# Will this change to a Trainium2 kernel pass its check?

The kernel runs 3 model parts in a row (wan, longf, mobilellm) on the 8 cores of one Trainium2 chip. It is written with Tile and Bass and kept as a source tree under src/, which a build step joins into one file. The check builds it, runs it in the instruction-level simulator with the race detector on, and compares the outputs with a reference. The source before the change passes.

## The change

~~~diff
--- a/src/common/columns.py
+++ b/src/common/columns.py
@@ -3,7 +3,7 @@
 from src.common.transpose import flip
 class Columns:
     def __init__(self):
-        self.of, self.staged = {}, {}
+        self.of, self.staged, self.tiles = {}, {}, {}
     def load(self, k, name, vectors, more=(), queue=None):
         nc = k.nc
         rows = sum(v[2] for v in vectors)
@@ -18,7 +18,7 @@
                     moves.append((stage[at + first:at + first + full, :], src[0:full * P].rearrange("(n p) -> n p", p=P) if rest else src.rearrange("(n p) -> n p", p=P)))
                 if rest:
                     moves.append((stage[at + first + full:at + first + full + 1, 0:rest], src[full * P:full * P + rest].unsqueeze(0)))
-            self.of[vec] = out[:, at:at + n]
+            self.of[vec], self.tiles[vec] = out[:, at:at + n], out
             at += n
         k.stream.group(name, moves + [m[:2] for m in more], [stage] + [m[2] for m in more], queue)
         self.staged[name] = stage, out, rows
@@ -29,6 +29,8 @@
         k.nc.vector.tensor_copy(out[:], turned[:, 0:rows])
     def __getitem__(self, name):
         return self.of[name]
+    def tile(self, name):
+        return self.tiles[name]
     def one(self, name, i):
         return self.of[name][:, i:i + 1]
 
--- /dev/null
+++ b/src/common/section.py
@@ -0,0 +1,45 @@
+from collections import Counter
+from types import SimpleNamespace
+from src.common.matmul import accumulate
+ENGINES = ("scalar", "vector")
+class Step:
+    def __init__(self, bank, groups, evacuate):
+        self.bank, self.groups, self.evacuate = bank, groups, evacuate
+class Semaphores:
+    BANKS = 4
+    def __init__(self, k):
+        name = lambda *parts: k.tc.alloc_semaphore("_".join(map(str, parts)))
+        self.sets = [{b: (name("filled", s, b), {e: name("drained", s, b, e) for e in ENGINES}) for b in range(self.BANKS)} for s in range(2)]
+        self.turn = 0
+    def next(self):
+        self.turn ^= 1
+        return self.sets[self.turn]
+def run(k, name, banks, steps, reads, writes):
+    sems, filled, drained = k.sections.next(), Counter(), Counter()
+    for s in steps:
+        filled[s.bank] += 1
+        drained.update((s.bank, e) for e in s.evacuate)
+    done = {(sems[b][0], n): [*reads, banks[b]] for b, n in filled.items()}
+    done |= {(sems[b][1][e], n): [*reads, *writes, banks[b]] for (b, e), n in drained.items()}
+    fills, drains = Counter(), Counter()
+    with k.tc.tile_critical(name=name, done=done):
+        whole = SimpleNamespace(ins=k.tc.active_crit_inst)
+        for s in steps:
+            is_filled, is_drained = sems[s.bank]
+            for e in ENGINES:
+                if drains[s.bank, e]:
+                    k.nc.tensor.wait_ge(is_drained[e], drains[s.bank, e])
+            for out, pairs in s.groups:
+                last = accumulate(k, out, pairs)
+            last.then_inc(is_filled, 1)
+            fills[s.bank] += 1
+            turn = is_filled, fills[s.bank]
+            for e, functions in s.evacuate.items():
+                getattr(k.nc, e).wait_ge(*turn)
+                for f in functions:
+                    end = f()
+                end.then_inc(is_drained[e], 1)
+                drains[s.bank, e] += 1
+                turn = is_drained[e], drains[s.bank, e]
+    return whole
+
--- a/src/common/stream.py
+++ b/src/common/stream.py
@@ -8,6 +8,8 @@
         self.n, self.tiles = -(-rows // P), {}
     def needs(self):
         return [Need(f"{self.name}.{lo}", 2 * self.n * width, stage, self.last) for lo, width, stage in self.cuts]
+    def over(self, lo=0, hi=1 << 30):
+        return [self.tiles[first] for first, width, _ in self.cuts if first < hi and lo < first + width]
     def at(self, j, lo, width):
         first, _, _ = next(c for c in self.cuts if c[0] <= lo and lo + width <= c[0] + c[1])
         return self.tiles[first][0:min(P, self.rows - P * j), j, lo - first:lo - first + width]
--- a/src/schedule.py
+++ b/src/schedule.py
@@ -6,6 +6,7 @@
 from src.common.later import Later
 from src.common.output import LastStore, Store
 from src.common.rank import Rank
+from src.common.section import Semaphores
 from src.common.stream import Stream
 from src.longf import config as longf_config
 from src.longf import layer as longf_layer
@@ -29,6 +30,7 @@
         psum = stack.enter_context(k.tc.psum_pool(name="banks", bufs=1))
         k.arena, k.banks, k.rank, k.columns = Arena(sbuf, needs(), STAGES, ROOM), Banks(psum), Rank(), Columns()
         k.stream = Stream(k, wan_plan.weights(k) + longf_plan.weights(k) + mobilellm_plan.weights(k))
+        k.sections = Semaphores(k)
         k.consts = Consts(k)
         later = Later()
         y = wan_layer.run(k, k.stream.at, later)
--- a/src/wan/ffn.py
+++ b/src/wan/ffn.py
@@ -1,4 +1,4 @@
-from src.common import evacuate
+from src.common import evacuate, section
 from src.common.exchange import swap_pair
 from src.common.kernel import ACT, ALU, F32, P
 from src.common.matmul import accumulate
@@ -15,13 +15,14 @@
             evacuate.affine(k, both[:, 0, i, :], c[:, i, :], scale[:, i:i + 1], shift[:, i:i + 1], act=i % 4 != 3)
     return both, swap_pair(k, both[:, 1], both[:, 0])
 def up(k, both):
-    hid, w = k.tile("w_hid", [P, UNITS, 256]), k.stream["w_w_up"]
-    for u in range(UNITS):
-        n, acc = units(u), k.banks.mm()
-        for sides in ((0, 1), (1, 2)) if u < 4 else ((0, 2),):
-            out = acc[0:n, sides[0] * 128:sides[1] * 128]
-            accumulate(k, out, [(w.at(j, u * 128, n), both[:, sides[0]:sides[1], j, :]) for j in range(K)])
-        last = k.nc.scalar.activation(hid[0:n, u, :], acc[0:n, 0:256], ACT.Gelu_apprx_tanh, bias=k.columns["b_up"][0:n, u:u + 1])
+    nc, hid, w, banks = k.nc, k.tile("w_hid", [P, UNITS, 256]), k.stream["w_w_up"], [k.banks.mm(), k.banks.mm()]
+    def step(u):
+        n, acc = units(u), banks[u % 2]
+        sides = ((0, 1), (1, 2)) if u < 4 else ((0, 2),)
+        groups = [(acc[0:n, a * 128:b * 128], [(w.at(j, u * 128, n), both[:, a:b, j, :]) for j in range(K)]) for a, b in sides]
+        gelu = lambda: nc.scalar.activation(hid[0:n, u, :], acc[0:n, 0:256], ACT.Gelu_apprx_tanh, bias=k.columns["b_up"][0:n, u:u + 1])
+        return section.Step(u % 2, groups, {"scalar": [gelu]})
+    last = section.run(k, "w_up", banks, [step(u) for u in range(UNITS)], [both, k.columns.tile("b_up"), *w.over()], [hid])
     load_log_exp(k, last)
     return hid
 class Down:
@@ -33,14 +34,15 @@
         self.project(0, 6)
         self.in0 = self.swap(0)
     def project(self, first, n):
-        k, w, part = self.k, self.k.stream["w_w_down"], self.sent[first // self.FIRST]
-        for m in range(first, first + n, 2):
-            acc, two = k.banks.mm(), min(2, first + n - m)
-            for i in range(two):
-                accumulate(k, acc[:, i * 256:i * 256 + 256], [(w.at(u, (m + i) * 128, 128), self.hid[0:units(u), u, :]) for u in range(UNITS)])
-            halves, at = acc[:, 0:two * 256].rearrange("p (i t) -> p i t", i=two), m % self.FIRST
-            k.nc.scalar.copy(part[:, at:at + two, :], halves[:, :, 128:256])
-            k.nc.vector.tensor_copy(self.ff[:, m:m + two, :], halves[:, :, 0:128])
+        k, w, part, banks = self.k, self.k.stream["w_w_down"], self.sent[first // self.FIRST], [self.k.banks.mm() for _ in range(2)]
+        def step(m):
+            acc, two, at = banks[m // 2 % 2], min(2, first + n - m), m % self.FIRST
+            groups = [(acc[:, i * 256:i * 256 + 256], [(w.at(u, (m + i) * 128, 128), self.hid[0:units(u), u, :]) for u in range(UNITS)]) for i in range(two)]
+            halves = acc[:, 0:two * 256].rearrange("p (i t) -> p i t", i=two)
+            theirs = lambda: k.nc.scalar.copy(part[:, at:at + two, :], halves[:, :, 128:256])
+            ours = lambda: k.nc.vector.tensor_copy(self.ff[:, m:m + two, :], halves[:, :, 0:128])
+            return section.Step(m // 2 % 2, groups, {"scalar": [theirs], "vector": [ours]})
+        section.run(k, f"w_down{first}", banks, [step(m) for m in range(first, first + n, 2)], [self.hid, *w.over(first * 128, (first + n) * 128)], [part, self.ff])
     def swap(self, i):
         theirs = self.k.tile(f"w_part_in{i}", [P, self.FIRST, 128])
         swap_pair(self.k, theirs[:], self.sent[i][:])
~~~

## Review

The diff makes the w_up and w_down loops of src/wan/ffn.py each use two fixed results of k.banks.mm() inside a manual critical section. Which tiles, loads and swaps surround these loops in the file before the change?

~~~text
$ cat -n src/wan/ffn.py | sed -n '1,80p'
1	from src.common import evacuate
2	from src.common.exchange import swap_pair
3	from src.common.kernel import ACT, ALU, F32, P
4	from src.common.matmul import accumulate
5	from src.common.norm import layer_norm_columns
6	from src.common.tables import load_log_exp
7	from src.wan.config import D, EPS, K, UNITS, units
8	def normed(k, x2, low, shift, scale):
9	    nc, both = k.nc, k.tile("w_h2", [P, 2, K, 128])
10	    c, rstd = layer_norm_columns(k, "w_n2", x2[:], low, K, D, EPS, 128)
11	    for m in range(0, K, 4):
12	        part = c[:, m:m + 4, :]
13	        nc.vector.tensor_tensor(part, part, rstd[:].unsqueeze(1).to_broadcast([P, 4, 128]), ALU.mult)
14	        for i in range(m, m + 4):
15	            evacuate.affine(k, both[:, 0, i, :], c[:, i, :], scale[:, i:i + 1], shift[:, i:i + 1], act=i % 4 != 3)
16	    return both, swap_pair(k, both[:, 1], both[:, 0])
17	def up(k, both):
18	    hid, w = k.tile("w_hid", [P, UNITS, 256]), k.stream["w_w_up"]
19	    for u in range(UNITS):
20	        n, acc = units(u), k.banks.mm()
21	        for sides in ((0, 1), (1, 2)) if u < 4 else ((0, 2),):
22	            out = acc[0:n, sides[0] * 128:sides[1] * 128]
23	            accumulate(k, out, [(w.at(j, u * 128, n), both[:, sides[0]:sides[1], j, :]) for j in range(K)])
24	        last = k.nc.scalar.activation(hid[0:n, u, :], acc[0:n, 0:256], ACT.Gelu_apprx_tanh, bias=k.columns["b_up"][0:n, u:u + 1])
25	    load_log_exp(k, last)
26	    return hid
27	class Down:
28	    FIRST = 6
29	    def __init__(self, k, hid, x2, gate):
30	        self.k, self.hid, self.gate, self.x2 = k, hid, gate, x2
31	        self.ff, self.rows = k.tile("w_ff", [P, K, 128], F32), k.tile("w_yT", [P, K, 128])
32	        self.sent = [k.tile(f"w_part{i}", [P, self.FIRST, 128]) for i in range(2)]
33	        self.project(0, 6)
34	        self.in0 = self.swap(0)
35	    def project(self, first, n):
36	        k, w, part = self.k, self.k.stream["w_w_down"], self.sent[first // self.FIRST]
37	        for m in range(first, first + n, 2):
38	            acc, two = k.banks.mm(), min(2, first + n - m)
39	            for i in range(two):
40	                accumulate(k, acc[:, i * 256:i * 256 + 256], [(w.at(u, (m + i) * 128, 128), self.hid[0:units(u), u, :]) for u in range(UNITS)])
41	            halves, at = acc[:, 0:two * 256].rearrange("p (i t) -> p i t", i=two), m % self.FIRST
42	            k.nc.scalar.copy(part[:, at:at + two, :], halves[:, :, 128:256])
43	            k.nc.vector.tensor_copy(self.ff[:, m:m + two, :], halves[:, :, 0:128])
44	    def swap(self, i):
45	        theirs = self.k.tile(f"w_part_in{i}", [P, self.FIRST, 128])
46	        swap_pair(self.k, theirs[:], self.sent[i][:])
47	        return theirs
48	    def handed(self):
49	        k, ff, y = self.k, self.ff, self.k.tile("w_y", [P, 8, self.FIRST, 16])
50	        groups = lambda t: t[:, m, :].rearrange("p (g s) -> p g s", s=16)
51	        k.nc.vector.tensor_tensor(ff[:, 0:self.FIRST, :], ff[:, 0:self.FIRST, :], self.in0[:], ALU.add)
52	        for m in range(self.FIRST):
53	            k.nc.vector.scalar_tensor_tensor(y[:, :, m, :], groups(ff), self.gate[:, m:m + 1], groups(self.x2), ALU.mult, ALU.add)
54	        self.y = y
55	        return y
56	    def swap_rest(self):
57	        self.in1 = self.swap(1)
58	    def tiles(self):
59	        k, ff, rows, n = self.k, self.ff, self.rows, self.FIRST
60	        k.nc.scalar.copy(rows[:, 0:n, :].rearrange("p m (g s) -> p m g s", s=16), self.y[:].rearrange("p g m s -> p m g s"))
61	        k.nc.vector.tensor_tensor(ff[:, n:K, :], ff[:, n:K, :], self.in1[:], ALU.add)
62	        for m in range(n, K):
63	            k.nc.vector.scalar_tensor_tensor(rows[:, m, :], ff[:, m, :], self.gate[:, m:m + 1], self.x2[:, m, :], ALU.mult, ALU.add)
64	        return [rows[:, m, :] for m in range(K)]
~~~

src/wan/ffn.py showed that each unit took its own k.banks.mm() at line 20 and each step of up to two column blocks took one at line 38, with Tile ordering reads and writes, and that the peer half both[:, 1] comes from swap_pair at line 16. Where are mm, accumulate, swap_pair, critical sections, banks and semaphores defined or used in the source?

~~~text
$ grep -rnE 'def (mm|accumulate|swap_pair|load_log_exp|wide|units)|tile_critical|alloc_semaphore|banks\.[a-z]+\(|then_inc|wait_ge|Down\(|active_crit|\.project\(' src
src/wan/norm1.py:21:            turned = k.banks.flip()
src/wan/norm1.py:32:        turned = k.banks.flip()
src/wan/cross.py:15:    sums = k.banks.flip(F32)
src/wan/cross.py:28:        acc = self.k.banks.wide()
src/wan/cross.py:39:        acc = self.k.banks.mm()
src/wan/config.py:11:def units(u):
src/wan/layer.py:76:    return ffn.Down(k, hid, x2, gate2)
src/wan/kvq.py:10:        acc = k.banks.mm()
src/wan/kvq.py:16:        rot = k.banks.flip(F32)
src/wan/kvq.py:32:    kr, sums = k.tile("w_kr", [P, 3, 512]), k.banks.wide()
src/wan/kvq.py:42:    rk, acc = k.tile("w_rk", [P, 640], F32), k.banks.wide()
src/wan/kvq.py:50:        acc = k.banks.mm()
src/wan/kvq.py:62:    q, sums = k.tile("w_q", [P, 3, 512]), k.banks.wide()
src/wan/kvq.py:69:    (rows, arrived), rq, acc = sums, k.tile("w_rq", [P, 4], F32), k.banks.flip(F32)
src/wan/memory.py:11:        turned = k.banks.flip()
src/wan/memory.py:20:    acc = k.banks.mm()
src/wan/memory.py:27:    sums = k.banks.flip(F32)
src/wan/memory.py:32:    pay, acc = k.tile("w_mem_pay", [P, 768]), k.banks.mm()
src/wan/attention.py:10:        acc, j = self.k.banks.wide(), self.job
src/wan/attention.py:24:        acc, at = self.k.banks.mm(), slice(self.i * 128, self.i * 128 + 128)
src/wan/begin.py:27:        turned, t = k.banks.flip(), k.tile("w_" + name, [P, 512])
src/wan/ffn.py:20:        n, acc = units(u), k.banks.mm()
src/wan/ffn.py:33:        self.project(0, 6)
src/wan/ffn.py:38:            acc, two = k.banks.mm(), min(2, first + n - m)
src/wan/attn_out.py:6:        acc = k.banks.mm()
src/wan/attn_out.py:16:        wide, mm = k.banks.wide(), k.banks.mm()
src/wan/modulation.py:8:    rows, out, turned = k.tile("w_cond_rows", [K, P]), k.tile("w_silu", [P, K]), k.banks.flip()
src/wan/modulation.py:14:    acc, weights = k.banks.wide(), k.stream[name]
src/wan/modulation.py:24:    turned, out = k.banks.flip(F32), k.tile(name, [P, 8, n], F32)
src/mobilellm/tail.py:7:    acc = k.banks.wide()
src/mobilellm/tail.py:22:        acc, act = k.banks.mm(), k.tile("m_act", [P, 4 * T], F32, bufs=2)
src/mobilellm/attention.py:12:        k, job, acc = self.k, self.job, self.k.banks.wide()
src/mobilellm/attention.py:34:        self.acc = [k.banks.mm(), k.banks.mm()]
src/mobilellm/begin.py:15:        four, t, turned = k.tile("m_angle_four", [T, 4, 32]), k.tile("m_" + name, [P, T]), k.banks.flip()
src/mobilellm/qkv.py:30:    acc = k.banks.wide()
src/mobilellm/qkv.py:35:    rot, flat = k.banks.wide(), qk[:].rearrange("p m t -> p (m t)")
src/mobilellm/qkv.py:48:    acc = k.banks.mm()
src/common/norm.py:25:    sums = k.banks.mm()[:, 0:tokens]
src/common/norm.py:39:    sums = k.banks.mm()[:, 0:tokens]
src/common/output.py:13:            m, turned = min(8, n - lo), k.banks.flip()
(61 lines in all)
~~~

The grep listed k.banks.mm() callers such as src/common/norm.py:25 and src/wan/ffn.py:38, but its first 40 of 61 lines did not reach the definitions. The name k.banks comes from Banks(psum) in the diff's src/schedule.py hunk. How many slots does mm have in src/common/banks.py, and can two live results of mm be distinct banks?

~~~text
$ cat -n src/common/banks.py | sed -n '1,40p'
1	from src.common.kernel import BF16, F32, P
2	class Banks:
3	    def __init__(self, pool):
4	        self.pool = pool
5	    def wide(self):
6	        return self.pool.tile([P, 1024], F32, name="wide", tag="wide", bufs=2)
7	    def mm(self):
8	        return self.pool.tile([P, 512], F32, name="mm", tag="mm", bufs=2)
9	    def flip(self, dtype=BF16):
10	        return self.pool.tile([P, 1024 if dtype == BF16 else 512], dtype, name="flip", tag="flip", bufs=2)
~~~

The earlier grep listed no tile_critical use in its printed lines, and the diff's src/common/section.py opens one with done and named semaphores. Where do the libraries define tile_critical, done, alloc_semaphore and active_crit_inst?

~~~text
$ grep -rnE 'tile_critical|alloc_semaphore|active_crit_inst|done: |CriticalSection' lib/concourse
(library or docs, not printed)
~~~

src/common/banks.py:8 gives mm two slots, so a section's two banks can be distinct but fill the tag. The lib grep pointed to lib/concourse/tile_rust.pyi:734 and 849-854. What does tile_critical promise about done, entry waits and counts?

~~~text
$ cat -n lib/concourse/tile_rust.pyi | sed -n '845,924p'
(library or docs, not printed)
~~~

Those stub lines gave the signature of tile_critical with done but no promise. The diff passes done a map from semaphore and count to tiles. Which documentation lines define done, the clearing of section semaphores and their reuse?

~~~text
$ grep -rnE 'done=|`done`|tile_critical.*(clear|wait|reset|semaphore)|alloc_semaphore|two sections|cleared' docs
(library or docs, not printed)
~~~

The grep pointed to docs/trainium-docs/programming-models/02-tile.md:118-173, whose line 147 says listed counts start at the section's entry and may be shared. Which rules there govern the waits at entry, the order of body instructions, and reuse of one semaphore by later sections?

~~~text
$ cat -n docs/trainium-docs/programming-models/02-tile.md | sed -n '116,175p'
(library or docs, not printed)
~~~

02-tile.md:147-161 showed that a listed count is carried across sections, that an increment waits for the previous section's total, and that body instructions wait for earlier tensor work. The diff passes whole to load_log_exp and uses accumulate, k.tile and both. Where are these defined, and where does project run a second time?

~~~text
$ grep -rnE 'def (accumulate|load_log_exp|swap_pair|tile|needs)\b|load_log_exp\(|\bproject\(|swap_rest|handed\(|"b_up"|add_manual_dep|w_w_(up|down)|w_hid|w_h2|w_part|w_ff|alloc_semaphore|UNITS =|^K\b|D,? .*=' src
src/wan/cross.py:14:    project(k, k.stream["w_w_cq"], x, use)
src/wan/config.py:1:D, HALF, TOKENS, HEADS, GROUP, MEM = 1536, 512, 128, 12, 384, 128
src/wan/config.py:2:K, EPS, SCALE = D // 128, 1e-6, 0.088388348
src/wan/config.py:3:HIDDEN, UNITS = 2240, 18
src/wan/layer.py:5:def project(k, enter):
src/wan/layer.py:41:    attention, arrived, xT, sent, share = project(k, enter)
src/wan/plan.py:7:def needs():
src/wan/plan.py:34:         Need("w_h2", 4 * D, "w_norm2", "w_up"),
src/wan/plan.py:35:         Need("w_hid", 2 * UNITS * 256, "w_up", "l_qkv"), *(Need(f"w_part{i}", 1536, "w_down", "l_attn") for i in range(2)), *(Need(f"w_part_in{i}", 1536, "w_down", "l_attn") for i in range(2)),
src/wan/plan.py:36:         Need("w_ff", 4 * D, "w_down", "l_attn"), Need("w_y", D, "w_down", "l_attn"), Need("w_yT", 2 * D, "w_down", "m_out"), Need("w_yn", 2 * D, "l_attn", "m_end")]
src/wan/plan.py:51:            Weight("w_w_up", D, [(0, 640, "w_out"), (640, 640, "w_out"), (1280, 960, "w_cq")], "w_up", source("up")),
src/wan/plan.py:52:            Weight("w_w_down", 2240, even(D, ["w_cq", "w_cq", "w_up", "w_up"]), "l_qkv", source("down"))]
src/wan/begin.py:16:    k.columns.load(k, "w_vec1", [whole("b_o"), cq, whole("b_co"), whole("b_down"), ("b_up", [(ins["wan_b_up"][:], 0, 18)], 18)])
src/wan/ffn.py:9:    nc, both = k.nc, k.tile("w_h2", [P, 2, K, 128])
src/wan/ffn.py:18:    hid, w = k.tile("w_hid", [P, UNITS, 256]), k.stream["w_w_up"]
src/wan/ffn.py:24:        last = k.nc.scalar.activation(hid[0:n, u, :], acc[0:n, 0:256], ACT.Gelu_apprx_tanh, bias=k.columns["b_up"][0:n, u:u + 1])
src/wan/ffn.py:25:    load_log_exp(k, last)
src/wan/ffn.py:31:        self.ff, self.rows = k.tile("w_ff", [P, K, 128], F32), k.tile("w_yT", [P, K, 128])
src/wan/ffn.py:32:        self.sent = [k.tile(f"w_part{i}", [P, self.FIRST, 128]) for i in range(2)]
src/wan/ffn.py:33:        self.project(0, 6)
src/wan/ffn.py:35:    def project(self, first, n):
src/wan/ffn.py:36:        k, w, part = self.k, self.k.stream["w_w_down"], self.sent[first // self.FIRST]
src/wan/ffn.py:45:        theirs = self.k.tile(f"w_part_in{i}", [P, self.FIRST, 128])
src/wan/ffn.py:48:    def handed(self):
src/wan/ffn.py:56:    def swap_rest(self):
src/wan/attn_out.py:4:def project(k, weights, x, use):
src/wan/attn_out.py:45:    project(k, k.stream["w_w_co"], mix, use)
src/wan/modulation.py:11:    load_log_exp(k, k.nc.scalar.activation(out[:], turned[:, 0:K], ACT.Silu))
src/mobilellm/config.py:1:D, T, TOKENS, HEADS, GROUPS, LANES, HIDDEN, EPS, SCALE = 1152, 64, 512, 18, 6, 64, 1536, 1e-6, 0.125
src/mobilellm/config.py:2:K, U = D // 128, HIDDEN // 128
src/mobilellm/tail.py:6:def project(k, weights, x):
src/mobilellm/tail.py:13:    acc = project(k, k.stream["m_w_o"], mix)
src/mobilellm/tail.py:33:    acc = project(k, k.stream["m_w_down"], hid[:, :, 1, :])
src/mobilellm/tail.py:36:    acc = project(k, k.stream["m_w_down"], hid[:, :, 0, :])
src/mobilellm/plan.py:5:def needs():
src/schedule.py:23:def needs():
src/schedule.py:35:        x = longf_qkv.take(k, y.handed())
src/common/arena.py:47:    def tile(self, name, shape, dtype, bufs=1):
src/common/stream.py:9:    def needs(self):
src/common/stream.py:22:        self.ring = [k.tc.alloc_semaphore(f"stream{i}") for i in range(RING)]
(59 lines in all)
~~~

The grep gave src/wan/config.py:1-3 (12 column blocks, 18 units) and the w_w_up and w_w_down cuts in src/wan/plan.py:51-52, and showed stream semaphores at src/common/stream.py:22, but not the definition of load_log_exp or a second call of Down.project. How are the streamed weight tiles loaded and ordered?

~~~text
$ cat -n src/common/stream.py | sed -n '1,70p'
1	from concourse import mybir
2	from src.common.arena import Need
3	from src.common.kernel import BF16, P
4	RING, PIECE = 16, 3072
5	class Weight:
6	    def __init__(self, name, rows, cuts, last, source, run=99):
7	        self.name, self.rows, self.cuts, self.last, self.source, self.run = name, rows, cuts, last, source, run
8	        self.n, self.tiles = -(-rows // P), {}
9	    def needs(self):
10	        return [Need(f"{self.name}.{lo}", 2 * self.n * width, stage, self.last) for lo, width, stage in self.cuts]
11	    def at(self, j, lo, width):
12	        first, _, _ = next(c for c in self.cuts if c[0] <= lo and lo + width <= c[0] + c[1])
13	        return self.tiles[first][0:min(P, self.rows - P * j), j, lo - first:lo - first + width]
14	def even(columns, stages):
15	    width = columns // len(stages)
16	    assert width * len(stages) == columns
17	    return [(i * width, width, s) for i, s in enumerate(stages)]
18	class Stream:
19	    def __init__(self, k, weights):
20	        self.k, self.weights, self.count = k, {w.name: w for w in weights}, 0
21	        self.after = None
22	        self.ring = [k.tc.alloc_semaphore(f"stream{i}") for i in range(RING)]
23	    def at(self, stage, after=None):
24	        self.after = after
25	        for w in self.weights.values():
26	            for lo, width, when in w.cuts:
27	                if when == stage:
28	                    self._load(w, lo, width)
29	    def _load(self, w, lo, width):
30	        tile = w.tiles[lo] = self.k.tile(f"{w.name}.{lo}", [P, w.n, width], BF16)
31	        step, full = min(w.run, max(1, round(PIECE / (2 * width)))), w.rows // P
32	        pieces = [(tile[:, j:min(j + step, full), :], w.source(j, min(step, full - j), lo, width)) for j in range(0, full, step)]
33	        if w.rows % P:
34	            pieces.append((tile[0:w.rows % P, full:full + 1, :], w.source(full, 1, lo, width)))
35	        self.group(f"{w.name}.{lo}", [(out, src.rearrange("(k p) n -> p k n", p=out.shape[0])) for out, src in pieces], [tile])
36	    def group(self, name, moves, tiles, queue=None):
37	        sem = self.ring[self.count % RING]
38	        self.count += 1
39	        with self.k.tc.tile_critical(name=name, done={(sem, 16 * len(moves)): tiles}):
40	            if self.after is not None:
41	                info = mybir.DependencyInfo(mybir.DependencyClass.Sync, mybir.DependencyReason.DATA)
42	                self.k.tc.add_manual_dep(self.k.tc.active_crit_inst, self.after.ins.name, info, reason="the stream rests beside an exchange")
43	            for out, src in moves:
44	                (queue or self.k.nc.sync).dma_start(out=out, in_=src).then_inc(sem, 16)
45	    def __getitem__(self, name):
46	        return self.weights[name]
47	def plain(ap):
48	    return lambda j, n, lo, width: ap[j * P:min((j + n) * P, ap.shape[0]), lo:lo + width]
~~~

src/common/stream.py:30-44 showed each weight tile loaded in a listed section on one of 16 ring semaphores taken in turn, with the tile listed in done, so waits on w.over() tiles are Tile's. ffn.py:6 imports load_log_exp from src/common/tables.py. What does it do with the whole-section object that up now passes?

~~~text
$ cat -n src/common/tables.py | sed -n '1,50p'
1	LOG_EXP = "natural_log_exp_and_others"
2	def load_log_exp(k, after):
3	    with k.tc.issue_after(after.ins):
4	        k.log_exp = k.nc.scalar.preload_act_table_set(LOG_EXP)
~~~

stream.py:30 and ffn.py:18 take tiles from k.tile, and the grep pointed to src/common/arena.py:47. Does the arena place tiles by pool, with releases that wait for their users?

~~~text
$ cat -n src/common/arena.py | sed -n '1,75p'
1	import math
2	import random
3	from concourse import mybir
4	ALIGN = 32
5	class Need:
6	    def __init__(self, name, size, first, last):
7	        self.name, self.size, self.first, self.last = name, -(-size // ALIGN) * ALIGN, first, last
8	def _fit(needs, at, room, top):
9	    placed, offsets = [], {}
10	    for n in needs:
11	        a, b = at[n.first], at[n.last]
12	        busy = sorted((o, o + m.size) for o, m in placed if at[m.first] <= b and a <= at[m.last])
13	        holes, spot = [], 0
14	        for lo, hi in busy + [(room, room)]:
15	            if spot + n.size <= lo:
16	                holes.append((spot, lo))
17	            spot = max(spot, hi)
18	        if not holes:
19	            return None, n
20	        spot = holes[-1][1] - n.size if n.name in top else holes[0][0]
21	        placed.append((spot, n))
22	        offsets[n.name] = spot
23	    return offsets, None
24	def pack(needs, stages, room, tries=3000):
25	    at = {s: i for i, s in enumerate(stages)}
26	    assert len({n.name for n in needs}) == len(needs), sorted(n.name for n in needs)
27	    for i, s in enumerate(stages):
28	        live = sum(n.size for n in needs if at[n.first] <= i <= at[n.last])
29	        assert live <= room, f"{s}: {live} of {room} bytes, largest {[(n.name, n.size) for n in sorted(needs, key=lambda n: -n.size) if at[n.first] <= i <= at[n.last]][:12]}"
30	    stuck = {}
31	    for seed in range(tries):
32	        rng = random.Random(seed)
33	        span = {n.name: at[n.last] - at[n.first] + 1 for n in needs}
34	        weight = {n.name: n.size * (rng.uniform(0.3, 1.7) * span[n.name] ** rng.choice((0, 0.3, 0.6)) if seed else 1.0) for n in needs}
35	        top = {n.name for n in needs if seed % 3 and (span[n.name] > 3 if seed % 3 == 1 else rng.random() < 0.3)}
36	        for name in stuck:
37	            weight[name] *= rng.uniform(0.8, 1 + stuck[name])
38	        offsets, missing = _fit(sorted(needs, key=lambda n: (-weight[n.name], at[n.first], n.name)), at, room, top)
39	        if offsets:
40	            return offsets
41	        stuck[missing.name] = min(stuck.get(missing.name, 0) + 0.2, 4)
42	    raise AssertionError(f"no packing found: {stuck}")
43	class Arena:
44	    def __init__(self, pool, needs, stages, room):
45	        self.pool, self.sizes = pool, {n.name: n.size for n in needs}
46	        self.offsets = pack(needs, stages, room)
47	    def tile(self, name, shape, dtype, bufs=1):
48	        each = math.prod(shape[1:]) * mybir.dt.size(dtype)
49	        each = -(-each // ALIGN) * ALIGN
50	        assert bufs * each <= self.sizes[name], f"{name}: {bufs} x {each} bytes, planned {self.sizes[name]}"
51	        return self.pool.tile(shape, dtype, name=name, tag=name, bufs=bufs, offset=self.offsets[name])
~~~

The tables.py result showed issue_after(after.ins) ahead of the table load; arena.py:47-51 showed pool tiles at one fixed offset per name, with bufs slots, and no release call there. That issue_after takes a section, and that bank slots wait, stays likely. section.py in the diff calls then_inc on the result of accumulate: what does src/common/matmul.py return?

~~~text
$ cat -n src/common/matmul.py | sed -n '1,40p'
1	def accumulate(k, out, pairs):
2	    pairs = list(pairs)
3	    for i, (a, b) in enumerate(pairs):
4	        last = k.nc.tensor.matmul(out, lhsT=a, rhs=b, start=i == 0, stop=i == len(pairs) - 1)
5	    return last
6	def spread(ap, shape):
7	    while len(ap.shape) < len(shape):
8	        ap = ap.unsqueeze(len(ap.shape))
9	    return ap.to_broadcast(shape)
~~~

src/common/matmul.py:4-5 answered the question: accumulate returns its last matmul, so the filled increment follows a complete group. The hazards of bank reuse, carried counts, missing done tiles and weight cuts are closed by lines read; issue_after on a section, the semaphore budget and the second project caller stay open. Does the changed kernel pass?

## Verdict

1. The change puts the w_up and w_down loops into done= sections with two mm banks each. Before, Tile ordered each matmul and evacuation; now section.py does so inside the body.
2. Bank reuse: banks.py:8 gives mm two slots. A refill makes PE wait for the bank's earlier scalar count, and in w_down also for its vector count. Scalar waits for filled, and vector waits for scalar's count, so no read loses its wait. matmul.py:4-5 returns the last matmul, which carries the increment.
3. Counts: each semaphore has one incrementing engine. An increment past a waited value needs PE's next fill of that bank, which waits for each drain of its earlier fill. w_up totals nine per bank over 18 units; w_down0 gives banks 0, 1, 0. Later sections reuse a set; 02-tile.md:147 and 157 add the entry count and hold increments until the earlier total.
4. Outside the body: done lists both, b_up, hid, part, ff, the banks and the weights. stream.py:14-17 and plan.py:52 give cuts of 384 columns, so over(0, 768) covers the two read cuts, and over(768, 1536) would cover the others.
5. Open: load_log_exp (tables.py:3) receives the section's instruction; whether issue_after accepts it was not read, and it likely does. The semaphore budget for 24 names, the second project call and the swap at ffn.py:16 as a cause of deadlock were not traced to their ends.
6. The heaviest risk, bank reuse, comes out ordered; the kernel likely passes.

Forecast: passes.

## The check

~~~text
tile_stack_wan_longf_mobilellm.py: 47 modules, 1640 lines
Relative error of output 0 in the simulator: 2.211e-03
Relative error of output 1 in the simulator: 4.345e-03
Relative error of output 2 in the simulator: 5.199e-03
1 passed
~~~

## What the pass rests on

The check printed 1 passed, with relative errors of at most 5.199e-03. Bank reuse was judged the heaviest risk, since a section has two banks for up to 18 fills. Does the run fail once PE refills a bank without waiting for its drained counts?

The PE wait on is_drained in src/common/section.py keeps the matmuls of a step off a bank until scalar, and in w_down also vector, have read the previous result in it. Tile adds no waits between instructions of a section's body, so without this wait step 2 of w_up may write bank 0 while the Gelu of step 0 still reads it. The race detector should report the unordered PSUM accesses of PE and the scalar engine as a data race; the done counts still reach their totals, so no deadlock is due.

~~~diff
--- a/src/common/section.py
+++ b/src/common/section.py
@@ -26,9 +26,6 @@
         whole = SimpleNamespace(ins=k.tc.active_crit_inst)
         for s in steps:
             is_filled, is_drained = sems[s.bank]
-            for e in ENGINES:
-                if drains[s.bank, e]:
-                    k.nc.tensor.wait_ge(is_drained[e], drains[s.bank, e])
             for out, pairs in s.groups:
                 last = accumulate(k, out, pairs)
             last.then_inc(is_filled, 1)
~~~

The build should accept the kernel, and the simulator should stop with RaceCondition on an mm bank of the w_up section, between a PE matmul and the scalar Gelu two steps earlier. A SemaphoreRace on filled is less likely.

~~~text
tile_stack_wan_longf_mobilellm.py: 47 modules, 1637 lines
E   concourse.bass_interp.WorkerRaceCondition: Worker process crashed during simulation: 3 (exit code 1), 4 (exit code 1), 6 (exit code 1)
E   Worker 3 raised bass_rust.PsumBankConflict: PSUM bank conflict (core 2): PE WRITE(mm_3168) and the earlier Activation READ(mm_3168) both use PSUM bank 6, partitions 0-31, and nothing orders them: the earlier instruction is Activation instruction #110 and engine PE is only synchronized with Activation instructions through #109. Two engines may not access one 2048-byte PSUM bank within the same 32-partition quadrant at the same time, reads included and whether or not their bytes overlap (here partitions 0-127 on Activation and 0-127 on PE): the bank is one single-ported RAM per partition and the hardware does not arbitrate. On trn2 the NEFF runs to completion and NRT reports TRAINIUM_NC_ERROR_TYPE_PSUM_COLLISION (NRT_EXEC_COMPLETED_WITH_ERR, code 1004), a colliding read can return corrupted data and a colliding Activation or DVE write is mostly dropped; measured for every pairing of a PE write, an Activation read or write and a DVE read or write in one block, clean across quadrants and across banks. Order the two with a semaphore wait, or put them on different banks. (neuron-cc's s
E   Prior Instruction I-3197 : ACT Activation wait:S[filled_1_0]>=1 out=[dt.bfloat16@w_hid_3167_set:[[4608, 128], [1, 256]]] in=[dt.float32@mm_3168_set:[[512, 128], [1, 256]], dt.float32@w_vec1_1224_set+48:[[66, 128], [1, 1]], 1, 0] func=ActivationFunctionType.Gelu_apprx_tanh  update:S[drained_1_0_scalar]++1 layer=timed_kernel
E   Current Instruction I-3224 :  PE Matmult out=[dt.float32@mm_3168_set:[[512, 128], [1, 128]]] in=[dt.bfloat16@w_h2_2915_set:[[3072, 128], [1, 128]], dt.bfloat16@w_w_up.0_2284_set+256:[[7680, 128], [1, 128]]] start_tensor_calc=True stop_tensor_calc=False tile_size=(128, 128) tile_position=(0, 0)  layer=timed_kernel
E   Prior READ AP: PhysicalAccessPattern(ap=[[512, 128], [1, 256]], offset=0, dtype=dt.float32, dynamic_ap_info=None, memref='mm_3168', memsetref='mm_3168_set', shape_register=None, bass_ap=None)
E   Current WRITE AP: PhysicalAccessPattern(ap=[[512, 128], [1, 128]], offset=0, dtype=dt.float32, dynamic_ap_info=None, memref='mm_3168', memsetref='mm_3168_set', shape_register=None, bass_ap=None)
E   Prior Instruction Traceback:
E     File "test_sim_stack_wan_longf_mobilellm.py", line 1161, in test_tile_stack_wan_longf_mobilellm
E       _rtest()
E     File "test_sim_stack_wan_longf_mobilellm.py", line 867, in test_tile_stack_wan_longf_mobilellm
E       _ret = tile_stack_wan_longf_mobilellm_kernel(tc, ins, outs)
E     File "src/main.py:9, in tile_stack_wan_longf_mobilellm_kernel
E       schedule__run(common_kernel__Kernel(tc, ins, outs))
E     File "src/schedule.py:36, in schedule__run
E       y = wan_layer__run(k, k.stream.at, later)
E     File "src/wan/layer.py:72, in wan_layer__run
E       hid = wan_ffn__up(k, both)
E     File "src/wan/ffn.py:25, in wan_ffn__up
E       last = common_section__run(k, "w_up", banks, [step(u) for u in range(wan_config__UNITS)], [both, k.columns.tile("b_up"), *w.over()], [hid])
E     File "src/common/section.py:37, in common_section__run
E       end = f()
E     File "src/wan/ffn.py:23, in <lambda>
E       gelu = lambda: nc.scalar.activation(hid[0:n, u, :], acc[0:n, 0:256], common_kernel__ACT.Gelu_apprx_tanh, bias=k.columns["b_up"][0:n, u:u + 1])
E   Current Instruction Traceback:
E     File "test_sim_stack_wan_longf_mobilellm.py", line 1161, in test_tile_stack_wan_longf_mobilellm
E       _rtest()
E     File "test_sim_stack_wan_longf_mobilellm.py", line 867, in test_tile_stack_wan_longf_mobilellm
E       _ret = tile_stack_wan_longf_mobilellm_kernel(tc, ins, outs)
E     File "src/main.py:9, in tile_stack_wan_longf_mobilellm_kernel
E       schedule__run(common_kernel__Kernel(tc, ins, outs))
E     File "src/schedule.py:36, in schedule__run
E       y = wan_layer__run(k, k.stream.at, later)
E     File "src/wan/layer.py:72, in wan_layer__run
E       hid = wan_ffn__up(k, both)
E     File "src/wan/ffn.py:25, in wan_ffn__up
E       last = common_section__run(k, "w_up", banks, [step(u) for u in range(wan_config__UNITS)], [both, k.columns.tile("b_up"), *w.over()], [hid])
E     File "src/common/section.py:30, in common_section__run
E       last = common_matmul__accumulate(k, out, pairs)
E     File "src/common/matmul.py:4, in common_matmul__accumulate
E       last = k.nc.tensor.matmul(out, lhsT=a, rhs=b, start=i == 0, stop=i == len(pairs) - 1)
E   (The other workers' errors are in this exception's `raised`, and on stderr.)
1 failed
~~~

## Why

In src/common/section.py, PE waits for a bank's drained counts before a later step's matmuls refill it. The changed kernel passed with these waits. With them removed, the run ended in WorkerRaceCondition: worker 3 raised PsumBankConflict in w_up, because nothing ordered PE's write to mm_3168 behind the scalar engine's earlier Gelu read of it. That Gelu waits for filled_1_0 and increments drained_1_0_scalar, the count that PE no longer awaited. This bears out the scalar wait in w_up; the runs do not isolate the vector wait in w_down, the carried counts or the done= lists. The source before the change and the changed version, which both passed, kept PE's refill of an mm bank ordered behind the earlier read; the version without that order in w_up failed.

Read before the verdict: src/wan/ffn.py:1-80, src/common/banks.py:1-40, lib/concourse/tile_rust.pyi:845-924, docs/trainium-docs/programming-models/02-tile.md:116-175, src/common/stream.py:1-70, src/common/tables.py:1-50, src/common/arena.py:1-75, src/common/matmul.py:1-40.
